# Will this change to a Trainium2 kernel pass its check?

The kernel runs 3 model parts in a row (gptneo, yuan, nllbd) on the 8 cores of one Trainium2 chip. It is written with Tile and Bass and kept as a source tree under src/, which a build step joins into one file. The check builds it, runs it in the instruction-level simulator with the race detector on, and compares the outputs with a reference. The source before the change passes.

## The change

~~~diff
--- a/src/common/warm.py
+++ b/src/common/warm.py
@@ -1,5 +1,8 @@
+from src.common.arena import PSUM
+from src.common.types import F32
 def run(core, n, bank, data):
     pe, mem = core.nc.tensor, core.mem
+    out = mem.in_bank(PSUM[bank][0], (512,), F32)
     for _ in range(n):
-        pe.matmul(mem[bank], mem["ident"], data, start=True, stop=True)
+        pe.matmul(out, mem["ident"], data, start=True, stop=True)
 
--- a/src/nllbd/prepare.py
+++ b/src/nllbd/prepare.py
@@ -10,7 +10,7 @@
         pe.wait_ge(sem[RING_NAMES[load % RING]], 16 * (load // RING + 1))
     pe.wait_ge(sem["y_mix"], 2)
     pe.wait_ge(sem["n_rowe"], 2 * i + j)
-    pe.wait_ge(sem["n_meme"], 5)
+    pe.wait_ge(sem["n_meme"], 4)
     at = first(ROWS, VECTORS[i][j])
     for r in range(8):
         vec = mem["vec_bf"][:, at + r : at + r + 1].to_broadcast([128, 128])
--- a/src/schedule.py
+++ b/src/schedule.py
@@ -11,7 +11,7 @@
 def run(core):
     gptneo.load_input(core)
     vectors.load(core)
-    sync = core.nc.sync
+    mem, sync = core.mem, core.nc.sync
     stream.issue(core, sync, gptneo.stream(core), gptneo.UP)
     stream.issue(core, sync, yuan.stream(core, sync.partition_id(), nllbd.sources(core), nllbd.projections(core)), gptneo.END)
     consts.build(core)
@@ -28,14 +28,14 @@
     reduce.run(core)
     output.residual(core, pid)
     keys.transpose(core, range(8, 16))
+    warm.run(core, 8, "y_sc0", mem["y_k0"][:, 0, :])
     project.run(core)
     rotary.turn(core)
     rotary.flip(core)
-    rotary.expand(core, 0)
-    scores.new(core)
     for n in range(16, 32):
         scores.cached(core, 0, [2 * n - 32, 2 * n - 31])
         keys.transpose(core, [n])
+    scores.new(core)
     rotary.expand(core, 1)
     softmax.run(core, 0)
     scores.cached(core, 1, range(16))
@@ -43,7 +43,6 @@
     sources.flip(core)
     scores.cached(core, 1, range(16, 32))
     sources.keys(core)
-    sources.values(core)
     values.run(core, 0, range(2))
     softmax.run(core, 1)
     values.close(core, 0)
@@ -70,16 +69,17 @@
     norms.send(core, 1, mem["n_x"], mem["n_x_bf"])
     residual.keep(core, 0)
     stream.issue(core, core.nc.scalar, nllbd.late(core, "c"), nllbd.W_CO)
-    prepare.row(core, 2, 0)
+    sources.values(core)
     norms.project(core, 1)
     attend.queries(core, 1)
     attend.run(core, 1)
-    prepare.row(core, 2, 1)
+    prepare.row(core, 2, 0)
     warm.run(core, 1, "warm", w)
     residual.add(core, 1)
     norms.send(core, 2, mem["n_x"], mem["n_x_bf"])
     residual.keep(core, 1)
-    warm.run(core, 10, "warm", w)
+    prepare.row(core, 2, 1)
+    warm.run(core, 3, "warm", w)
     norms.project(core, 2)
     ffn.run(core)
     output.spread(core)
--- a/src/yuan/plan.py
+++ b/src/yuan/plan.py
@@ -1,6 +1,6 @@
 import concourse.bass as bass
 from src.gptneo.plan import END
-SEMS = ["y_kt", "y_kta", "y_ktv", "y_norm", "y_tp", "y_hTa", "y_hTv", "y_proj", "y_rot", "y_qkv", "y_q", "y_qe", "y_sn", "y_sc"]
+SEMS = ["y_kt", "y_kta", "y_ktv", "y_norm", "y_tp", "y_hTa", "y_hTv", "y_proj", "y_rot", "y_qkv", "y_q", "y_qm", "y_qe", "y_sn", "y_sc"]
 SEMS += ["y_qx", "y_soft", "y_exp", "y_dg", "y_pv", "y_pn", "y_mx", "y_mix", "y_out", "y_y1", "y_res"]
 SLOTS = ["y_mixes", "y_y1_all"]
 K0, W_QKV, K1, V0 = (END + i for i in (1, 3, 6, 8))
--- a/src/yuan/project.py
+++ b/src/yuan/project.py
@@ -8,14 +8,14 @@
     nc, mem, sem = core.nc, core.mem, core.sem
     pe, act, dve, pool = nc.tensor, nc.scalar, nc.vector, nc.gpsimd
     y0, y0T, small, w = mem["y0"].rearrange("p r n -> p (r n)"), mem["y_y0T"], mem["small"], mem["y_w_qkv"]
+    pe.wait_ge(sem["g_y0_all"], ARRIVED)
+    flip.blocks(core, y0, y0T, mem["vec"][:, first(ROWS, "yuan_g_a") :][:, 0:16], None, "y_tp", "y_hTa", "y_hTv")
     act.wait_ge(sem["g_y0_all"], ARRIVED)
     act.activation(mem["y_sq"], y0, ACT.Square, accum_out=small[:, 0:1]).then_inc(sem["y_norm"], 1)
     dve.wait_ge(sem["y_norm"], 1)
     dve.tensor_scalar(small[:, 1:2], small[:, 0:1], 1.0 / 2048, 1e-6, ALU.mult, ALU.add).then_inc(sem["y_norm"], 1)
     pool.wait_ge(sem["y_norm"], 2)
     pool.tensor_tensor(small[:, 2:3], small[:, 1:2], mem["half"], ALU.pow).then_inc(sem["y_norm"], 1)
-    pe.wait_ge(sem["g_y0_all"], ARRIVED)
-    flip.blocks(core, y0, y0T, mem["vec"][:, first(ROWS, "yuan_g_a") :][:, 0:16], None, "y_tp", "y_hTa", "y_hTv")
     for i in (W_QKV, W_QKV + 1):
         pe.wait_ge(sem[RING_NAMES[i % RING]], 16 * (i // RING + 1))
     pe.wait_ge(sem["g_y0"], 1)
--- a/src/yuan/rotary.py
+++ b/src/yuan/rotary.py
@@ -21,7 +21,7 @@
     act.activation(out[:, 4:6, :].rearrange("p a b -> p (a b)"), mem["y_v"], ACT.Copy, scale=r).then_inc(sem["y_qkv"], 1)
 def flip(core):
     nc, mem, sem = core.nc, core.mem, core.sem
-    pe, act, dve = nc.tensor, nc.scalar, nc.vector
+    pe, dve = nc.tensor, nc.vector
     tp = mem["y_tp"]
     pe.wait_ge(sem["y_qkv"], 2)
     pe.wait_ge(sem["y_hTv"], 2)
@@ -29,15 +29,19 @@
         i = pe.transpose(tp[:, b, :], mem["y_qkv"][:, b, :], mem["ident"])
     i.then_inc(sem["y_q"], 1)
     dve.wait_ge(sem["y_q"], 1)
-    for b, name in ((0, "y_qm"), (2, "y_km")):
-        rows = tp[:, b : b + 2, :].rearrange("p h (s g l) -> p s l h g", s=2, l=2)
-        for s in range(2):
-            dve.tensor_copy(mem[name][:, s].rearrange("p (l h g) -> p l h g", l=2, h=2), rows[:, s])
+    rearranged(core, 0, "y_qm").then_inc(sem["y_qm"], 1)
+    expand(core, 0)
+    rearranged(core, 2, "y_km")
     dve.tensor_copy(mem["y_vT"], tp[:, 4:6, :]).then_inc(sem["y_qe"], 1)
+def rearranged(core, b, name):
+    rows = core.mem["y_tp"][:, b : b + 2, :].rearrange("p h (s g l) -> p s l h g", s=2, l=2)
+    for s in range(2):
+        i = core.nc.vector.tensor_copy(core.mem[name][:, s].rearrange("p (l h g) -> p l h g", l=2, h=2), rows[:, s])
+    return i
 def expand(core, s):
     dve, mem, sem = core.nc.vector, core.mem, core.sem
     qx = mem["y_qx"].rearrange("p g m -> p (g m)")
-    dve.wait_ge(sem["y_qe"], 1)
+    dve.wait_ge(sem["y_qm"], 1)
     if s == 0:
         dve.wait_ge(sem["zeros"], 1)
     else:
~~~

## Review

No result has been printed yet; only the change is known. It moves prepare.row, sources.values and scores.new in src/schedule.py. What is the order of the calls in src/schedule.py up to line 80 before the change?

~~~text
$ cat -n src/schedule.py | sed -n '1,80p'
1	from src.common import consts, exchange, stream, vectors, warm
2	from src.gptneo import down, norm, reduce, up
3	from src.gptneo import plan as gptneo
4	from src.nllbd import attend, ffn, prepare, residual, sources
5	from src.nllbd import norm as norms
6	from src.nllbd import plan as nllbd
7	from src.yuan import keys, output, project, rotary, scores, softmax, values
8	from src.yuan import plan as yuan
9	SEMS = consts.NAMES + stream.RING_NAMES + vectors.NAMES + gptneo.SEMS + yuan.SEMS + nllbd.SEMS
10	SLOTS = exchange.SLOTS + gptneo.SLOTS + yuan.SLOTS + nllbd.SLOTS
11	def run(core):
12	    gptneo.load_input(core)
13	    vectors.load(core)
14	    sync = core.nc.sync
15	    stream.issue(core, sync, gptneo.stream(core), gptneo.UP)
16	    stream.issue(core, sync, yuan.stream(core, sync.partition_id(), nllbd.sources(core), nllbd.projections(core)), gptneo.END)
17	    consts.build(core)
18	    pid = core.nc.gpsimd.partition_id()
19	    norm.run(core)
20	    gptneo.own_input(core, pid)
21	    vectors.own_gains(core, pid)
22	    consts.build_late(core)
23	    up.run(core)
24	    vectors.spread_turns(core)
25	    down.run(core)
26	    reduce.send_parts(core)
27	    keys.transpose(core, range(0, 8))
28	    reduce.run(core)
29	    output.residual(core, pid)
30	    keys.transpose(core, range(8, 16))
31	    project.run(core)
32	    rotary.turn(core)
33	    rotary.flip(core)
34	    rotary.expand(core, 0)
35	    scores.new(core)
36	    for n in range(16, 32):
37	        scores.cached(core, 0, [2 * n - 32, 2 * n - 31])
38	        keys.transpose(core, [n])
39	    rotary.expand(core, 1)
40	    softmax.run(core, 0)
41	    scores.cached(core, 1, range(16))
42	    softmax.new_value(core, 0)
43	    sources.flip(core)
44	    scores.cached(core, 1, range(16, 32))
45	    sources.keys(core)
46	    sources.values(core)
47	    values.run(core, 0, range(2))
48	    softmax.run(core, 1)
49	    values.close(core, 0)
50	    softmax.new_value(core, 1)
51	    values.run(core, 1, range(3))
52	    values.close(core, 1)
53	    values.send(core)
54	    prepare.row(core, 0, 0)
55	    warm.run(core, 3, "warm", core.mem["y_v1"][:, 0, :])
56	    output.run(core, 0)
57	    norms.send(core, 0, core.mem["y1_own"][:, 0:128], core.mem["y1_own"][:, 0:128])
58	def decode(core):
59	    mem = core.mem
60	    w = mem["n_w_qkv"].rearrange("p r n -> p (r n)")[:, 0:512]
61	    stream.issue(core, core.nc.scalar, nllbd.late(core, "a"), nllbd.W_O)
62	    prepare.row(core, 0, 1)
63	    norms.project(core, 0)
64	    attend.queries(core, 0)
65	    attend.run(core, 0)
66	    prepare.row(core, 1, 0)
67	    prepare.row(core, 1, 1)
68	    output.run(core, 1)
69	    residual.add(core, 0)
70	    norms.send(core, 1, mem["n_x"], mem["n_x_bf"])
71	    residual.keep(core, 0)
72	    stream.issue(core, core.nc.scalar, nllbd.late(core, "c"), nllbd.W_CO)
73	    prepare.row(core, 2, 0)
74	    norms.project(core, 1)
75	    attend.queries(core, 1)
76	    attend.run(core, 1)
77	    prepare.row(core, 2, 1)
78	    warm.run(core, 1, "warm", w)
79	    residual.add(core, 1)
80	    norms.send(core, 2, mem["n_x"], mem["n_x_bf"])
~~~

The list shows scores.new before the cached loop at lines 35 to 38, warm.run not present between keys.transpose and project.run, and sources.values at line 46 before values.run. The order of src/schedule.py up to line 80 is known. What does src/yuan/scores.py wait for and increment in new and cached?

~~~text
$ cat -n src/yuan/scores.py | sed -n '1,80p'
1	from src.yuan.keys import emptied_by_dve
2	def cached(core, s, groups):
3	    pe, mem, sem = core.nc.tensor, core.mem, core.sem
4	    acc = mem[f"y_sc{s}"].rearrange("p j i c -> p (j i c)")
5	    if groups[0] == 0:
6	        pe.wait_ge(sem["y_qx"], s + 1)
7	    for g in groups:
8	        n = 16 * s + g // 2
9	        if g % 2 == 0:
10	            if n % 3 == 1:
11	                pe.wait_ge(sem["y_kta"], n // 3 + 1)
12	            else:
13	                pe.wait_ge(sem["y_ktv"], emptied_by_dve(n))
14	        pe.matmul(acc, mem["y_qx"][:, g, :], mem[f"y_k{s}"][:, g, :], start=g == 0, stop=g == 31).then_inc(sem["y_sc"], 1)
15	def new(core):
16	    pe, mem, sem = core.nc.tensor, core.mem, core.sem
17	    pe.wait_ge(sem["y_qe"], 1)
18	    for s in range(2):
19	        i = pe.matmul(mem["y_sn"][:, s, :], mem["y_qm"][:, s, :], mem["y_km"][:, s, :], start=True, stop=True)
20	    i.then_inc(sem["y_sn"], 1)
~~~

Lines 2 to 20 of scores.py show waits on y_qx, y_kta, y_ktv and y_qe, and increments of y_sc and y_sn. Which PSUM banks are listed in src/common/arena.py from line 81 on, and which tiles share each?

~~~text
$ cat -n src/common/arena.py | sed -n '81,150p'
81	    "x_own": (R8 + 38 * KB, (256,), BF),
82	    "vrow": (R8 + 38 * KB + 512, (128,), BF),
83	    "mask": (R8 + 38 * KB + 768, (128,), BF),
84	    "ident": (R8 + 39 * KB, (128,), BF),
85	    "ones": (R8 + 39 * KB + 256, (128,), BF),
86	    "cs": (R8 + 39 * KB + 512, (2, 64), BF),
87	    "vec": (R8 + 40 * KB, (96,), F32),
88	    "vec_bf": (R8 + 40 * KB + 384, (96,), BF),
89	    "small": (R8 + 40 * KB + 576, (40,), F32),
90	    "half": (R8 + 40 * KB + 736, (1,), F32),
91	    "gown": (R8 + 40 * KB + 768, (3,), F32),
92	}
93	SBUF = REGIONS | GPTNEO | YUAN | NLLBD | KEPT
94	PSUM = {
95	    "vec_p": (7, (96,), BF),
96	    "cs_p": (7, (128,), F32),
97	    **{f"t{i}": (i, (4, 128), BF) for i in range(4)},
98	    **{f"g_dn{i}": (i, (2, 256), F32) for i in range(4)},
99	    **{f"g_up{i}": (4 + i, (4, 128), F32) for i in range(2)},
100	    "g_y0": (6, (256,), F32),
101	    **{f"y_kt{i}": ((4, 5, 7)[i], (2, 512), BF) for i in range(3)},
102	    "y_qk": (6, (4, 2, 64), F32),
103	    "y_v": (0, (256,), F32),
104	    "y_tp": (1, (6, 128), BF),
105	    "y_sn": (1, (2, 128), F32),
106	    "y_pn": (1, (128,), F32),
107	    **{f"y_sc{i}": (2 + i, (4, 4, 32), F32) for i in range(2)},
108	    **{f"y_mx{i}": ((0, 6)[i], (128,), F32) for i in range(2)},
109	    **{f"y_y1{c}": ((2, 5)[c], (128,), F32) for c in range(2)},
110	    "n_u0": (0, (256,), F32),
111	    "n_u1": (4, (256,), F32),
112	    "n_mx": (0, (128,), F32),
113	    "n_payp": (1, (128,), BF),
114	    "n_qp": (1, (128,), BF),
115	    "n_kp": (5, (128,), BF),
116	    **{f"n_htp{c}": ((1, 5)[c], (2, 128), BF) for c in range(2)},
117	    **{f"n_sc{h}": (2 + h, (384,), F32) for h in range(2)},
118	    **{f"n_dn{h}": (2 + h, (512,), F32) for h in range(2)},
119	    **{f"n_pt{h}": (4 + h, (3, 128), BF) for h in range(2)},
120	    "n_rowp": (6, (512,), F32),
121	    **{f"n_memp{c}": ((4, 5, 7)[c], (8, 128), BF) for c in range(3)},
122	    "n_memk": (5, (384,), F32),
123	    "n_memv": (7, (3, 128), F32),
124	    "n_y": (7, (128,), F32),
125	    "warm": (5, (512,), F32),
126	}
~~~

PSUM gives bank 7 to n_memv, n_y, n_memp2 and y_kt2, bank 1 to y_tp and y_sn, bank 2 to y_sc0. Hazards: n_memv against n_y in bank 7; y_sn over y_tp; warm over y_sc0. Which semaphores does src/yuan/rotary.py wait for before the change, and on which engines do flip and expand run?

~~~text
$ cat -n src/yuan/rotary.py | sed -n '1,60p'
1	from src.common.types import ACT, ALU
2	def turn(core):
3	    nc, mem, sem = core.nc, core.mem, core.sem
4	    act, dve = nc.scalar, nc.vector
5	    qk, t1, t2, r = mem["y_qk"], mem["y_t1"], mem["y_t2"], mem["small"][:, 2:3]
6	    out = mem["y_qkv"]
7	    turned = out[:, 0:4, :].rearrange("p a (b c) -> p a b c", b=2)
8	    cos = mem["cs"][:, 0:1, :].to_broadcast([128, 8, 64])
9	    sin = mem["cs"][:, 1:2, :].to_broadcast([128, 4, 64])
10	    dve.wait_ge(sem["vec"], 5)
11	    dve.wait_ge(sem["y_norm"], 3)
12	    dve.wait_ge(sem["y_proj"], 1)
13	    dve.scalar_tensor_tensor(t1.rearrange("p a b c -> p (a b) c"), qk.rearrange("p a b c -> p (a b) c"), r, cos, ALU.mult, ALU.mult)
14	    dve.scalar_tensor_tensor(t2[:, :, 0, :], qk[:, :, 1, :], r, sin, ALU.mult, ALU.mult)
15	    dve.scalar_tensor_tensor(t2[:, :, 1, :], qk[:, :, 0, :], r, sin, ALU.mult, ALU.mult).then_inc(sem["y_rot"], 1)
16	    dve.wait_ge(sem["y_rot"], 1)
17	    dve.tensor_tensor(turned[:, :, 0, :], t1[:, :, 0, :], t2[:, :, 0, :], ALU.subtract)
18	    dve.tensor_tensor(turned[:, :, 1, :], t1[:, :, 1, :], t2[:, :, 1, :], ALU.add).then_inc(sem["y_qkv"], 1)
19	    act.wait_ge(sem["y_norm"], 3)
20	    act.wait_ge(sem["y_proj"], 2)
21	    act.activation(out[:, 4:6, :].rearrange("p a b -> p (a b)"), mem["y_v"], ACT.Copy, scale=r).then_inc(sem["y_qkv"], 1)
22	def flip(core):
23	    nc, mem, sem = core.nc, core.mem, core.sem
24	    pe, act, dve = nc.tensor, nc.scalar, nc.vector
25	    tp = mem["y_tp"]
26	    pe.wait_ge(sem["y_qkv"], 2)
27	    pe.wait_ge(sem["y_hTv"], 2)
28	    for b in range(6):
29	        i = pe.transpose(tp[:, b, :], mem["y_qkv"][:, b, :], mem["ident"])
30	    i.then_inc(sem["y_q"], 1)
31	    dve.wait_ge(sem["y_q"], 1)
32	    for b, name in ((0, "y_qm"), (2, "y_km")):
33	        rows = tp[:, b : b + 2, :].rearrange("p h (s g l) -> p s l h g", s=2, l=2)
34	        for s in range(2):
35	            dve.tensor_copy(mem[name][:, s].rearrange("p (l h g) -> p l h g", l=2, h=2), rows[:, s])
36	    dve.tensor_copy(mem["y_vT"], tp[:, 4:6, :]).then_inc(sem["y_qe"], 1)
37	def expand(core, s):
38	    dve, mem, sem = core.nc.vector, core.mem, core.sem
39	    qx = mem["y_qx"].rearrange("p g m -> p (g m)")
40	    dve.wait_ge(sem["y_qe"], 1)
41	    if s == 0:
42	        dve.wait_ge(sem["zeros"], 1)
43	    else:
44	        dve.wait_ge(sem["y_sc"], 32)
45	    for i in range(4):
46	        x = dve.tensor_copy(qx[:, 32 * i :: 129][:, 0:32], mem["y_qm"][:, s, 32 * i : 32 * i + 32])
47	    x.then_inc(sem["y_qx"], 1)
~~~

In src/nllbd/sources.py, what do flip, keys and values wait for and increment, in particular n_meme?

~~~text
$ cat -n src/nllbd/sources.py | sed -n '1,80p'
1	from src.common.stream import RING, RING_NAMES
2	from src.common.vectors import WIDTHS, first
3	from src.nllbd.plan import MEM, W_CK, W_CV
4	def flip(core):
5	    pe, act, mem, sem = core.nc.tensor, core.nc.scalar, core.mem, core.sem
6	    pe.wait_ge(sem[RING_NAMES[MEM % RING]], 16 * (MEM // RING + 1))
7	    pe.wait_ge(sem["y_kta"], 11)
8	    pe.wait_ge(sem["y_ktv"], 21)
9	    act.wait_ge(sem["y_sc"], 32)
10	    for c in range(3):
11	        for r in range(8):
12	            x = pe.transpose(mem[f"n_memp{c}"][:, r, :], mem["n_mem"][:, c, r::8], mem["ident"])
13	        x.then_inc(sem["n_mem"], 1)
14	        act.wait_ge(sem["n_mem"], c + 1)
15	        act.copy(mem["n_memT"][:, :, c, :], mem[f"n_memp{c}"]).then_inc(sem["n_meme"], 1)
16	def keys(core):
17	    pe, act, mem, sem = core.nc.tensor, core.nc.scalar, core.mem, core.sem
18	    pe.wait_ge(sem[RING_NAMES[W_CK % RING]], 16 * (W_CK // RING + 1))
19	    pe.wait_ge(sem["n_meme"], 3)
20	    for r in range(8):
21	        pe.matmul(mem["n_memk"], mem["n_w_ck"][:, r, :], mem["n_memT"][:, r].rearrange("p c t -> p (c t)"), start=r == 0, stop=False)
22	    at = first(WIDTHS, "nllbd_b_ck")
23	    pe.matmul(mem["n_memk"], mem["brow"][0:1, at : at + 128], mem["ones"][0:1, 0:1].to_broadcast([1, 384]), start=False, stop=True).then_inc(sem["n_mem"], 1)
24	    act.wait_ge(sem["n_mem"], 4)
25	    act.copy(mem["n_ckT"], mem["n_memk"]).then_inc(sem["n_meme"], 1)
26	def values(core):
27	    pe, act, mem, sem = core.nc.tensor, core.nc.scalar, core.mem, core.sem
28	    pe.wait_ge(sem[RING_NAMES[W_CV % RING]], 16 * (W_CV // RING + 1))
29	    pe.wait_ge(sem["n_meme"], 4)
30	    at = first(WIDTHS, "nllbd_b_cv")
31	    for c in range(3):
32	        for r in range(8):
33	            pe.matmul(mem["n_memv"][:, c, :], mem["n_memT"][:, r, c, :], mem["n_w_cv"][:, r, :], start=c == 0 and r == 0, stop=False, skip_group_check=True)
34	        x = pe.matmul(mem["n_memv"][:, c, :], mem["ones"][0:1, :], mem["brow"][0:1, at : at + 128], start=False, stop=True, skip_group_check=True)
35	    x.then_inc(sem["n_mem"], 1)
36	    act.wait_ge(sem["n_mem"], 5)
37	    act.copy(mem["n_cv"], mem["n_memv"]).then_inc(sem["n_meme"], 1)
~~~

In src/nllbd/prepare.py, which tile does row write on the tensor engine, and who evacuates it?

~~~text
$ cat -n src/nllbd/prepare.py | sed -n '1,50p'
1	from src.common.stream import RING, RING_NAMES
2	from src.common.vectors import ROWS, WIDTHS, first
3	from src.nllbd.plan import BIAS, COL, SITES, W_CQ, W_QKV, W_UP, WIDTH
4	VECTORS = [(f"nllbd_g_{s}", f"nllbd_b_{s}") for s in SITES]
5	def row(core, i, j):
6	    pe, act, mem, sem = core.nc.tensor, core.nc.scalar, core.mem, core.sem
7	    site = SITES[i]
8	    w, ps, cols = mem[("n_w_qkv", "n_w_cq", "n_w_up")[i]], mem["n_rowp"][:, : WIDTH[site]], slice(COL[site], COL[site] + WIDTH[site])
9	    for load in (range(W_QKV, W_QKV + 3), [W_CQ], [W_UP])[i]:
10	        pe.wait_ge(sem[RING_NAMES[load % RING]], 16 * (load // RING + 1))
11	    pe.wait_ge(sem["y_mix"], 2)
12	    pe.wait_ge(sem["n_rowe"], 2 * i + j)
13	    pe.wait_ge(sem["n_meme"], 5)
14	    at = first(ROWS, VECTORS[i][j])
15	    for r in range(8):
16	        vec = mem["vec_bf"][:, at + r : at + r + 1].to_broadcast([128, 128])
17	        x = pe.matmul(ps, vec, w[:, r, :], start=r == 0, stop=r == 7 and j == 0)
18	    if j == 1:
19	        b = first(WIDTHS, BIAS[site])
20	        x = pe.matmul(ps, mem["ones"][0:1, :], mem["brow"][0:1, b : b + WIDTH[site]], start=False, stop=True)
21	    x.then_inc(sem["n_rows"], 1)
22	    act.wait_ge(sem["n_rows"], 2 * i + j + 1)
23	    act.copy(mem["n_rows"][:, j, cols], ps).then_inc(sem["n_rowe"], 1)
~~~

prepare.row waits n_meme 5, which sources.values posts at line 37. In src/nllbd/attend.py, where is n_cv read against n_meme 5?

~~~text
$ cat -n src/nllbd/attend.py | sed -n '1,75p'
1	from src.common.types import ACT, ALU, FREE
2	from src.common.exchange import gather
3	BLOCKS = (1, 3)
4	FLIPPED = (2, 1)
5	def queries(core, i):
6	    nc, mem, sem = core.nc, core.mem, core.sem
7	    pe, act, dve = nc.tensor, nc.scalar, nc.vector
8	    if i == 0:
9	        pe.wait_ge(sem["mask"], 2)
10	        for h in range(2):
11	            pe.matmul(mem[f"n_sc{h}"][:, :128], mem["ident"], mem["mask"], start=True, stop=False)
12	    pe.wait_ge(sem["n_post"], (2, 6)[i])
13	    for b, bank in ((0, "n_qp"), (1, "n_kp"))[: FLIPPED[i]]:
14	        pe.transpose(mem[bank], mem["n_out"][:, 128 * b : 128 * b + 128], mem["ident"]).then_inc(sem["n_flip"], 1)
15	    act.wait_ge(sem["n_flip"], 2 * i + 1)
16	    act.activation(mem["n_qT"], mem["n_qp"], ACT.Copy, scale=0.125).then_inc(sem["n_flipe"], 1)
17	    if i == 0:
18	        dve.wait_ge(sem["n_flip"], 2)
19	        dve.tensor_copy(mem["n_kT"], mem["n_kp"]).then_inc(sem["n_flipe"], 1)
20	def run(core, i):
21	    nc, mem, sem = core.nc, core.mem, core.sem
22	    pe, act, dve, pool = nc.tensor, nc.scalar, nc.vector, nc.gpsimd
23	    n, kT, small = 128 * BLOCKS[i], mem[("n_kT", "n_ckT")[i]], mem["small"]
24	    value = (lambda c: mem["n_out"][:, 256:384]) if i == 0 else (lambda c: mem["n_cv"][:, c, :])
25	    pe.wait_ge(sem["n_flipe"], (2, 3)[i])
26	    if i == 1:
27	        pe.wait_ge(sem["n_meme"], 5)
28	    for h in range(2):
29	        hs = slice(64 * h, 64 * h + 64)
30	        pe.matmul(mem[f"n_sc{h}"][:, :n], mem["n_qT"][hs, :], kT[hs, :], start=i == 1, stop=True).then_inc(sem["n_sc"], 1)
31	    for h in range(2):
32	        dve.wait_ge(sem["n_sc"], 2 * i + h + 1)
33	        dve.reduce_max(small[:, 32 + h : 33 + h], mem[f"n_sc{h}"][:, :n], FREE, negate=True).then_inc(sem["n_max"], 1)
34	    for h in range(2):
35	        act.wait_ge(sem["n_max"], 2 * i + h + 1)
36	        act.activation(mem["n_p"][:, h, :n], mem[f"n_sc{h}"][:, :n], ACT.Exp, bias=small[:, 32 + h : 33 + h], accum_out=small[:, 34 + h : 35 + h]).then_inc(sem["n_exp"], 1)
37	    for h in range(2):
38	        dve.wait_ge(sem["n_exp"], 2 * i + h + 1)
39	        dve.reciprocal(small[:, 36 + h : 37 + h], small[:, 34 + h : 35 + h]).then_inc(sem["n_prob"], 1)
40	        dve.wait_ge(sem["n_prob"], 4 * i + 2 * h + 1)
41	        dve.tensor_scalar(mem["n_pb"][:, h, :n], mem["n_p"][:, h, :n], small[:, 36 + h : 37 + h], None, ALU.mult).then_inc(sem["n_prob"], 1)
42	        pe.wait_ge(sem["n_prob"], 4 * i + 2 * h + 2)
43	        for c in range(BLOCKS[i]):
44	            x = pe.transpose(mem[f"n_pt{h}"][:, c, :], mem["n_pb"][:, h, 128 * c : 128 * c + 128], mem["ident"])
45	        x.then_inc(sem["n_pt"], 1)
46	    act.wait_ge(sem["n_pt"], 2 * i + 1)
47	    act.copy(mem["n_pT"][:, 0, : BLOCKS[i], :], mem["n_pt0"][:, : BLOCKS[i], :]).then_inc(sem["n_pte"], 1)
48	    dve.wait_ge(sem["n_pt"], 2 * i + 2)
49	    dve.tensor_copy(mem["n_pT"][:, 1, : BLOCKS[i], :], mem["n_pt1"][:, : BLOCKS[i], :]).then_inc(sem["n_ptv"], 1)
50	    pe.wait_ge(sem["n_post"], (4, 6)[i])
51	    for h in range(2):
52	        hs = slice(64 * h, 64 * h + 64)
53	        pe.wait_ge(sem[("n_pte", "n_ptv")[h]], i + 1)
54	        for c in range(BLOCKS[i]):
55	            x = pe.matmul(mem["n_mx"][hs, :], value(c)[:, hs], mem["n_pT"][:, h, c, :], start=c == 0, stop=c == BLOCKS[i] - 1)
56	    x.then_inc(sem["n_mix"], 1)
57	    act.wait_ge(sem["n_mix"], i + 1)
58	    if i == 1:
59	        act.wait_ge(sem["sent"], 96)
60	    act.copy(mem["n_mix_own"], mem["n_mx"]).then_inc(sem["n_mixe"], 1)
61	    pool.wait_ge(sem["n_mixe"], i + 1)
62	    gather(core, mem["n_mixes"], mem["n_mix_own"], ("n_mix_a", "n_mix_c")[i], "sent", "R p f -> S p R f")
~~~

In src/nllbd/norm.py, what do send and project do with n_rows, n_u0 and n_u1, and on which waits?

~~~text
$ cat -n src/nllbd/norm.py | sed -n '1,80p'
1	from src.common.exchange import ARRIVED, gather
2	from src.common.types import ACT, ALU, F32
3	from src.nllbd.plan import COL, SITES, WIDTH
4	BEFORE = (3, 5, 7)
5	def send(core, i, x, x_bf):
6	    nc, mem, sem = core.nc, core.mem, core.sem
7	    pe, act, dve, pool = nc.tensor, nc.scalar, nc.vector, nc.gpsimd
8	    pay = mem["n_pay"]
9	    for eng in (pe, dve):
10	        eng.wait_ge(*((sem["y_y1"], 1) if i == 0 else (sem["n_xc"], 2 * i - (eng is pe))))
11	    for eng in (act, dve):
12	        eng.wait_ge(sem["sent"], 16 * BEFORE[i])
13	    pe.transpose(mem["n_payp"], x_bf, mem["ident"]).then_inc(sem["n_payt"], 1)
14	    act.wait_ge(sem["gown"], 1)
15	    act.wait_ge(sem["n_payt"], i + 1)
16	    act.activation(pay[:, 0:128], mem["n_payp"], ACT.Copy, scale=mem["gown"][:, i : i + 1]).then_inc(sem["n_paye"], 1)
17	    dve.bn_stats(pay.bitcast(F32)[:, 64:70], x).then_inc(sem["n_pay"], 1)
18	    pool.wait_ge(sem["n_paye"], i + 1)
19	    pool.wait_ge(sem["n_pay"], i + 1)
20	    gather(core, mem["n_got"].bitcast(F32), pay.bitcast(F32), f"n_pay_{SITES[i]}", "sent", "R p f -> S p R f")
21	PIECES = (((0, 256), (256, 384)), ((0, 128),), ((0, 256), (256, 512)))
22	POSTS = (0, 4, 6, 10)
23	US = (0, 2, 3)
24	def project(core, i):
25	    nc, mem, sem = core.nc, core.mem, core.sem
26	    pe, dve, pool = nc.tensor, nc.vector, nc.gpsimd
27	    site = SITES[i]
28	    got, small, u, z = mem["n_got"], mem["small"], (mem["n_u0"], mem["n_u1"]), mem["n_z"]
29	    w, rows = mem[("n_w_qkv", "n_w_cq", "n_w_up")[i]], mem["n_rows"][:, :, COL[site] : COL[site] + WIDTH[site]]
30	    dve.wait_ge(sem[f"n_pay_{site}"], ARRIVED)
31	    dve.bn_aggr(small[:, 16:18], got.bitcast(F32)[:, :, 64:70]).then_inc(sem["n_stat"], 1)
32	    dve.wait_ge(sem["n_stat"], 3 * i + 1)
33	    dve.tensor_scalar(small[:, 18:19], small[:, 17:18], 1e-5, None, ALU.add).then_inc(sem["n_stat"], 1)
34	    pool.wait_ge(sem["n_stat"], 3 * i + 2)
35	    pool.tensor_tensor(small[:, 19:20], small[:, 18:19], mem["half"], ALU.pow).then_inc(sem["n_stat"], 1)
36	    pe.wait_ge(sem[f"n_pay_{site}"], ARRIVED)
37	    dve.wait_ge(sem["n_rowe"], 2 * i + 2)
38	    for j, (a, b) in enumerate(PIECES[i]):
39	        at = POSTS[i] + 2 * j
40	        for r in range(8):
41	            x = pe.matmul(u[j][:, : b - a], got[:, r, 0:128], w[:, r, a:b], start=r == 0, stop=r == 7)
42	        x.then_inc(sem["n_u"], 1)
43	        dve.wait_ge(sem["n_u"], US[i] + j + 1)
44	        dve.scalar_tensor_tensor(z[:, a:b], rows[:, 0, a:b], small[:, 16:17], u[j][:, : b - a], ALU.mult, ALU.subtract, reverse1=True).then_inc(sem["n_post"], 1)
45	        dve.wait_ge(sem["n_post"], at + 1)
46	        dve.wait_ge(sem["n_stat"], 3 * i + 3)
47	        dve.scalar_tensor_tensor(mem["n_out"][:, a:b], z[:, a:b], small[:, 19:20], rows[:, 1, a:b], ALU.mult, ALU.add).then_inc(sem["n_post"], 1)
~~~

What does src/nllbd/residual.py read from bank 7, and on which engine and count?

~~~text
$ cat -n src/nllbd/residual.py | sed -n '1,50p'
1	from src.common.exchange import ARRIVED
2	from src.common.stream import RING, RING_NAMES
3	from src.common.types import ALU
4	from src.common.vectors import WIDTHS, first
5	from src.nllbd.plan import W_CO, W_O
6	def add(core, i):
7	    nc, mem, sem = core.nc, core.mem, core.sem
8	    pe, act, dve = nc.tensor, nc.scalar, nc.vector
9	    acc, at = mem["n_y"], first(WIDTHS, ("nllbd_b_o", "nllbd_b_co")[i])
10	    pe.wait_ge(sem["n_xc"], 2 * i)
11	    pe.matmul(acc, mem["ones"][0:1, :], mem["brow"][0:1, at : at + 128], start=True, stop=False)
12	    if i == 0:
13	        pe.matmul(acc, mem["ident"], mem["y1_own"][:, 0:128], start=False, stop=False)
14	    else:
15	        pe.wait_ge(sem["n_x"], 1)
16	        pe.matmul(acc, mem["ident"], mem["n_x_bf"], start=False, stop=False)
17	        pe.matmul(acc, mem["ident"], mem["n_x_lo"], start=False, stop=False)
18	    load = (W_O, W_CO)[i]
19	    pe.wait_ge(sem[RING_NAMES[load % RING]], 16 * (load // RING + 1))
20	    pe.wait_ge(sem[("n_mix_a", "n_mix_c")[i]], ARRIVED)
21	    for r in range(8):
22	        x = pe.matmul(acc, mem["n_mixes"][:, r, :], mem[("n_w_o", "n_w_co")[i]][:, r, :], start=False, stop=r == 7)
23	    x.then_inc(sem["n_xs"], 1)
24	    act.wait_ge(sem["n_xs"], i + 1)
25	    act.copy(mem["n_x_bf"], acc).then_inc(sem["n_xc"], 1)
26	    dve.wait_ge(sem["n_xc"], 2 * i + 1)
27	    dve.tensor_copy(mem["n_x"], acc).then_inc(sem["n_xc"], 1)
28	def keep(core, i):
29	    dve, mem, sem = core.nc.vector, core.mem, core.sem
30	    dve.wait_ge(sem["n_xc"], 2 * i + 2)
31	    dve.tensor_tensor(mem["n_x_lo"], mem["n_x"], mem["n_x_bf"], ALU.subtract).then_inc(sem["n_x"], 1)
~~~

norm.py line 10 lets the tensor engine go at n_xc 1 for site 1, while residual.py line 27 reads n_y in bank 7 on the vector engine and posts n_xc 2: the late n_memv write has no wait for that. For warm, which reads y_k0: in src/yuan/keys.py, what are emptied_by_dve and the waits before each write of a y_kt bank?

~~~text
$ cat -n src/yuan/keys.py | sed -n '1,60p'
1	from src.common.stream import RING, RING_NAMES
2	from src.yuan.plan import K0, K1
3	def emptied_by_dve(n):
4	    return 2 * (n // 3) + (1 if n % 3 == 0 else 2)
5	def transpose(core, banks):
6	    nc, mem, sem = core.nc, core.mem, core.sem
7	    pe, act, dve = nc.tensor, nc.scalar, nc.vector
8	    for n in banks:
9	        if n % 8 == 0:
10	            i = K0 + n // 8 if n < 16 else K1 + n // 8 - 2
11	            pe.wait_ge(sem[RING_NAMES[i % RING]], 16 * (i // RING + 1))
12	        if n >= 3:
13	            if n % 3 == 1:
14	                pe.wait_ge(sem["y_kta"], n // 3)
15	            else:
16	                pe.wait_ge(sem["y_ktv"], emptied_by_dve(n - 3))
17	        elif n == 2:
18	            pe.wait_ge(sem["vec"], 5)
19	        ps = mem[f"y_kt{n % 3}"]
20	        for g in (2 * n, 2 * n + 1):
21	            for j in range(4):
22	                at = slice(128 * j, 128 * j + 128)
23	                i = pe.transpose(ps[:, g % 2, at], mem[f"y_k{g // 32}"][:, g % 32, at], mem["ident"])
24	        i.then_inc(sem["y_kt"], 1)
25	        out = mem[f"y_k{n // 16}"][:, 2 * n % 32 : 2 * n % 32 + 2, :]
26	        eng = act if n % 3 == 1 else dve
27	        eng.wait_ge(sem["y_kt"], n + 1)
28	        if n % 3 == 1:
29	            act.copy(out, ps).then_inc(sem["y_kta"], 1)
30	        else:
31	            dve.tensor_copy(out, ps).then_inc(sem["y_ktv"], 1)
~~~

For warm into bank 2, how does src/gptneo/down.py order the reads of g_dn2 against the tensor engine?

~~~text
$ grep -rnE . src/gptneo/down.py
1:from src.common.stream import RING, RING_NAMES
2:from src.gptneo.plan import DOWN, DOWN_PARTS
3:def run(core):
4:    nc, mem, sem = core.nc, core.mem, core.sem
5:    pe, act, dve = nc.tensor, nc.scalar, nc.vector
6:    w, hidT, part = mem["g_w_down"], mem["g_hidT"], mem["g_part"]
7:    pe.wait_ge(sem["g_hTa"], 2)
8:    pe.wait_ge(sem["g_hTv"], 2)
9:    for c, (first, last) in enumerate(DOWN_PARTS):
10:        pe.wait_ge(sem["g_hid"], 1 if last <= 4 else 2)
11:        pe.wait_ge(sem[RING_NAMES[(DOWN + c) % RING]], 16 * ((DOWN + c) // RING + 1))
12:        for n in range(4):
13:            for m in range(first, last):
14:                i = pe.matmul(mem[f"g_dn{n}"].rearrange("p s f -> p (s f)"), hidT[:, m, :], w[:, m, n * 512 : (n + 1) * 512], start=m == 0, stop=m == 7)
15:            if last == 8:
16:                i.then_inc(sem["g_dn"], 1)
17:    for n in range(4):
18:        out = part[:, 2 * n : 2 * n + 2, :]
19:        if n % 2 == 0:
20:            act.wait_ge(sem["g_dn"], n + 1)
21:            act.copy(out, mem[f"g_dn{n}"]).then_inc(sem["g_pa"], 1)
22:        else:
23:            dve.wait_ge(sem["g_dn"], n + 1)
24:            dve.tensor_copy(out, mem[f"g_dn{n}"]).then_inc(sem["g_pv"], 1)
~~~

Which tensor engine waits of src/gptneo/reduce.py stand ahead of warm?

~~~text
$ grep -rnE . src/gptneo/reduce.py
1:from src.common.vectors import WIDTHS, first
2:from src.common.exchange import ARRIVED, gather, scatter
3:def send_parts(core):
4:    sem, pool = core.sem, core.nc.gpsimd
5:    pool.wait_ge(sem["g_pa"], 2)
6:    pool.wait_ge(sem["g_pv"], 2)
7:    scatter(core, core.mem["g_got"], core.mem["g_part"], "g_parts", "sent", "R p S f -> S p R f", None)
8:def run(core):
9:    nc, mem, sem = core.nc, core.mem, core.sem
10:    pe, dve, pool = nc.tensor, nc.vector, nc.gpsimd
11:    acc, y0_own, y0 = mem["g_y0"], mem["y0_own"], mem["y0"]
12:    pe.wait_ge(sem["g_own"], 1)
13:    at = first(WIDTHS, "gptneo_b_down")
14:    pe.matmul(acc, mem["ident"], mem["x_own"], start=True, stop=False)
15:    pe.matmul(acc, mem["ones"][0:1, :], mem["brow"][0:1, at : at + 256], start=False, stop=False)
16:    pe.wait_ge(sem["g_parts"], ARRIVED)
17:    for r in range(8):
18:        i = pe.matmul(acc, mem["ident"], mem["g_got"][:, r], start=False, stop=r == 7)
19:    i.then_inc(sem["g_y0p"], 1)
20:    dve.wait_ge(sem["g_y0p"], 1)
21:    dve.tensor_copy(y0_own, acc).then_inc(sem["g_y0"], 1)
22:    pool.wait_ge(sem["g_y0"], 1)
23:    gather(core, y0, y0_own, "g_y0_all", "sent", "R p f -> S p R f")
~~~

down.py lines 19 to 24 and reduce.py lines 5, 6 and 16 order the g_dn reads before the tensor engine passes g_parts, so warm in bank 2 is covered. Does the check report the bank 7 accesses of n_y and n_memv as unordered?

## Verdict

1. sources.values moves from before values.run to after residual.keep(core, 0). It writes n_memv on the tensor engine; arena.py lines 123 and 124 put n_memv and n_y at the start of bank 7.
2. residual.py line 27 reads n_y on the vector engine, then posts n_xc 2. Before, the next write of bank 7 was residual.add(core, 1), which waits n_xc 2 at line 10.
3. Now the tensor engine passes norm.py line 10 with n_xc 1 (2 * 1 - 1), which the scalar copy at residual.py line 25 posts. sources.py lines 28 and 29 add the W_CV load and n_meme 4, both unrelated to that read. The n_memv write is unordered with the n_y read: this fires.
4. n_meme 4 in prepare.py: it still covers n_memk in bank 5 for warm; attend.py line 27 keeps 5 for n_cv.
5. Warm in bank 2: g_parts (reduce.py lines 5, 6, 16) follows the g_dn reads; keys.py line 16 covers y_k0.
6. scores.new: y_qe follows the y_tp reads; expand(1) needs y_sc 32, which cached gives without y_sn. y_qm 1 follows both y_qm copies.

Forecast: data race.

## The check

~~~text
tile_stack_gptneo_yuan_nllbd.py: 33 modules, 1081 lines
E   concourse.bass_interp.WorkerRaceCondition: Worker process crashed during simulation: 1 (exit code 1), 2 (exit code 1), 3 (exit code 1), 4 (exit code 1), 5 (exit code 1), 6 (exit code 1), 7 (exit code 1), 8 (exit code 1)
E   Worker 1 raised bass_rust.PsumBankConflict: PSUM bank conflict (core 0): DVE READ(bank7) and the earlier PE WRITE(bank7) both use PSUM bank 7, partitions 0-31, and nothing orders them: the earlier instruction is PE instruction #981 and engine DVE is only synchronized with PE instructions through #979. Two engines may not access one 2048-byte PSUM bank within the same 32-partition quadrant at the same time, reads included and whether or not their bytes overlap (here partitions 0-127 on PE and 0-127 on DVE): the bank is one single-ported RAM per partition and the hardware does not arbitrate. On trn2 the NEFF runs to completion and NRT reports TRAINIUM_NC_ERROR_TYPE_PSUM_COLLISION (NRT_EXEC_COMPLETED_WITH_ERR, code 1004), a colliding read can return corrupted data and a colliding Activation or DVE write is mostly dropped; measured for every pairing of a PE write, an Activation read or write and a DVE read or write in one block, clean across quadrants and across banks. Order the two with a semaphore wait, or put them on different banks. (neuron-cc's scheduler fences such pairs, in a 
E   Prior Instruction I-1778 :  PE Matmult wait:S[n_meme]>=4 out=[dt.float32@bank7_set:[[512, 128], [1, 128]]] in=[dt.bfloat16@timed_kernel/n_w_cv_144_set:[[1024, 128], [1, 128]], dt.bfloat16@timed_kernel/n_memT_1141_set:[[3072, 128], [1, 128]]] start_tensor_calc=True stop_tensor_calc=False tile_size=(128, 128) tile_position=(0, 0)  layer=timed_kernel
E   Current Instruction I-1752 : DVE TensorCopy wait:S[n_xc]>=1 out=[dt.float32@timed_kernel/n_x_1751_set:[[128, 128], [1, 128]]] in=[dt.float32@bank7_set:[[512, 128], [1, 128]]]  update:S[n_xc]++1 layer=timed_kernel
E   Prior WRITE AP: PhysicalAccessPattern(ap=[[512, 128], [1, 128]], offset=0, dtype=dt.float32, dynamic_ap_info=None, memref='bank7', memsetref='bank7_set', shape_register=None, bass_ap=None)
E   Current READ AP: PhysicalAccessPattern(ap=[[512, 128], [1, 128]], offset=0, dtype=dt.float32, dynamic_ap_info=None, memref='bank7', memsetref='bank7_set', shape_register=None, bass_ap=None)
E   Prior Instruction Traceback:
E     File "test_sim_stack_gptneo_yuan_nllbd.py", line 1161, in test_tile_stack_gptneo_yuan_nllbd
E       _rtest()
E     File "test_sim_stack_gptneo_yuan_nllbd.py", line 867, in test_tile_stack_gptneo_yuan_nllbd
E       _ret = tile_stack_gptneo_yuan_nllbd_kernel(tc, ins, outs)
E     File "src/main.py:24, in tile_stack_gptneo_yuan_nllbd_kernel
E       schedule__decode(core)
E     File "src/schedule.py:72, in schedule__decode
E       nllbd_sources__values(core)
E     File "src/nllbd/sources.py:33, in nllbd_sources__values
E       pe.matmul(mem["n_memv"][:, c, :], mem["n_memT"][:, r, c, :], mem["n_w_cv"][:, r, :], start=c == 0 and r == 0, stop=False, skip_group_check=True)
E   Current Instruction Traceback:
E     File "test_sim_stack_gptneo_yuan_nllbd.py", line 1161, in test_tile_stack_gptneo_yuan_nllbd
E       _rtest()
E     File "test_sim_stack_gptneo_yuan_nllbd.py", line 867, in test_tile_stack_gptneo_yuan_nllbd
E       _ret = tile_stack_gptneo_yuan_nllbd_kernel(tc, ins, outs)
E     File "src/main.py:24, in tile_stack_gptneo_yuan_nllbd_kernel
E       schedule__decode(core)
E     File "src/schedule.py:68, in schedule__decode
E       nllbd_residual__add(core, 0)
E     File "src/nllbd/residual.py:27, in nllbd_residual__add
E       dve.tensor_copy(mem["n_x"], acc).then_inc(sem["n_xc"], 1)
E   (The other workers' errors are in this exception's `raised`, and on stderr.)
1 failed
~~~

## Finding the cause

The check reports the bank 7 accesses as unordered: a PsumBankConflict between the tensor engine write at sources.py line 33 and the vector engine read at residual.py line 27. The edit adds one wait in sources.values. Does the run then pass, or does it name a further unordered pair?

The message names PE matmul #981 (sources.py line 33, called at schedule.py line 72), which writes n_memv in bank 7, and the DVE copy of n_y from bank 7 into n_x (residual.py line 27). The scalar copy at residual.py line 25 posts n_xc 1. The tensor engine goes on at n_xc 1 in norms.send(core, 1) (norm.py line 10), and then waits in sources.values for the W_CV load and n_meme 4 (sources.py lines 28 and 29). The vector copy also starts at n_xc 1 and posts n_xc 2 when done, which no tensor engine wait ahead of the n_memv write asks for. The change set it off by moving sources.values(core) behind residual.keep(core, 0).

~~~diff
--- a/src/nllbd/sources.py
+++ b/src/nllbd/sources.py
@@ -27,6 +27,7 @@
     pe, act, mem, sem = core.nc.tensor, core.nc.scalar, core.mem, core.sem
     pe.wait_ge(sem[RING_NAMES[W_CV % RING]], 16 * (W_CV // RING + 1))
     pe.wait_ge(sem["n_meme"], 4)
+    pe.wait_ge(sem["n_xc"], 2)
     at = first(WIDTHS, "nllbd_b_cv")
     for c in range(3):
         for r in range(8):
~~~

The check likely passes. The added wait holds the n_memv write until the vector engine has read n_y; n_xc 2 depends on residual.add(core, 0), whose tensor engine part stands ahead of it, so no cycle arises. The next n_xc increments follow residual.add(core, 1), behind this wait.

~~~text
tile_stack_gptneo_yuan_nllbd.py: 33 modules, 1082 lines
Relative error of output 0 in the simulator: 2.730e-03
Relative error of output 1 in the simulator: 3.998e-03
Relative error of output 2 in the simulator: 6.332e-03
1 passed
~~~

## Why

The change places sources.values(core) behind residual.keep(core, 0) in src/schedule.py, so its n_memv write in bank 7 comes after residual.add(core, 0) has filled n_y there. The vector engine copy of n_y at residual.py line 27 starts at n_xc 1 and posts n_xc 2. Ahead of the write, the tensor engine had waited for n_xc 1 (norm.py line 10), the W_CV load and n_meme 4, none of which follows that copy. The run ended in PsumBankConflict, naming sources.py line 33 and residual.py line 27. With a tensor engine wait for n_xc 2 added in sources.values and the rest of the change kept, the check passed.

In these runs, the bank 7 write after n_y failed with the count that starts the vector copy, n_xc 1, and held with the count that this copy posts, n_xc 2, which residual.add(core, 1) also awaits before its own write.

Read before the verdict: src/schedule.py:1-80, src/yuan/scores.py:1-80, src/common/arena.py:81-150, src/yuan/rotary.py:1-60, src/nllbd/sources.py:1-80, src/nllbd/prepare.py:1-50, src/nllbd/attend.py:1-75, src/nllbd/norm.py:1-80, src/nllbd/residual.py:1-50, src/yuan/keys.py:1-60.
